# Will this change to a Trainium2 kernel pass its check?

The kernel runs 3 model parts in a row (qwen306, citri, f5) on the 8 cores of one Trainium2 chip. It is written with Tile and Bass and kept as a source tree under src/, which a build step joins into one file. The check builds it, runs it in the instruction-level simulator with the race detector on, and compares the outputs with a reference. The source before the change passes.

## The change

~~~diff
--- a/src/citri/output.py
+++ b/src/citri/output.py
@@ -1,13 +1,12 @@
 from src.citri import plan
 from src.citri.config import D, KD, OWN, T
-from src.common import exchange, turn
+from src.common import turn
 from src.common.base import BF16, P
 def run(ctx):
-    nc, y1 = ctx.nc, ctx.kept["y1T"]
-    whole = ctx.kept["y1_whole"] = nc.dram_tensor("y1_whole", [T, D], BF16)
+    y1 = ctx.kept["y1T"]
     t = ctx.bank("y1_turned", [OWN, KD, P], BF16, 2)
     turn.blocks(ctx, t, [y1[:, k, :] for k in range(KD)])
     mine = ctx.sb("y1_rows", [OWN, KD, P], BF16, plan.NAT)
     turn.evacuate(ctx, False, mine, t)
-    exchange.to_first(ctx, whole[:, :], [(0, OWN, mine.rearrange("t k d -> t (k d)"))])
+    ctx.kept["to_first"].send(ctx.outs[1], [T, D], [(0, OWN, mine.rearrange("t k d -> t (k d)"))])
 
--- a/src/common/exchange.py
+++ b/src/common/exchange.py
@@ -1,5 +1,5 @@
 from concourse.replica_groups import get_cc_xor_peer_info
-from src.common.base import CORES, ENG
+from src.common.base import BF16, CORES, ENG
 ALL = [list(range(CORES))]
 def _send(ctx, recv, send, **pattern):
     with ctx.tc.collective(replica_groups=ALL, shared_outs=[recv], sems=1) as cc:
@@ -10,28 +10,51 @@
     _send(ctx, recv, send, rearrange=pattern)
 def gather(ctx, recv, send, pattern="R p f -> S p R f"):
     _send(ctx, recv, send, repeat=pattern)
-def to_first(ctx, whole, parts):
-    tc = ctx.tc
-    for first, rows, tile in parts:
-        ctx.nc.gpsimd.dma_start(out=whole[first : first + rows, :], in_=tile)
-    with tc.collective(replica_groups=ALL, shared_outs=[whole], sems=1, stream="out") as cc:
-        (sem,) = cc.sems
-        for arm in tc.SwitchCoreId([ENG.Pool]):
+class ToFirst:
+    def __init__(self, ctx):
+        self.ctx, self.sem, self.total, self.pairs = ctx, ctx.tc.alloc_semaphore("rows_arrived", fresh=True), {}, []
+        self.count, self.flag = 0, ctx.tc.alloc_semaphore("rows_flag")
+    def peer(self, arm, rank):
+        return get_cc_xor_peer_info(arm.logical - arm.logical % CORES + rank, rank, node_id_4=arm.node_id_4)
+    def send(self, out, shape, parts):
+        nc, name = self.ctx.nc, f"rows{self.count}"
+        self.count += 1
+        whole, own = (nc.dram_tensor(f"{name}_{n}", shape, BF16) for n in ("whole", "own"))
+        self.pairs.append((out, whole, own, [(first, rows) for first, rows, _ in parts]))
+        for first, rows, tile in parts:
+            nc.sync.dma_start(out=own[first : first + rows, :], in_=tile)
+        for arm in self.ctx.tc.SwitchCoreId([ENG.Pool]):
             rank = arm.logical % CORES
-            to_0 = lambda r: get_cc_xor_peer_info(arm.logical - rank + r, r, node_id_4=arm.node_id_4)
             if rank == 0:
-                cc.wait_entry_barrier(synchronizes=[whole])
-                total = sum(to_0(r).peer_dma_mask.bit_count() for r in range(1, CORES))
-                cc.wait_inc(sem, total * len(parts), acquire=[whole])
+                masks = [self.peer(arm, r).peer_dma_mask for r in range(1, CORES)]
+                self.total[int(arm)] = self.total.get(int(arm), 0) + sum(m.bit_count() for m in masks) * len(parts)
                 continue
-            peer = to_0(rank)
+            peer = self.peer(arm, rank)
             for first, rows, tile in parts:
-                out = whole[first + rows * rank : first + rows * (rank + 1), :]
-                where = dict(pid=peer.peer_pid, routing_id=peer.peer_routing_id, dma_engine_mask=peer.peer_dma_mask)
-                cc.remote_dma(out, tile, remote_sem=sem, **where)
-def store(ctx, pairs):
-    for arm in ctx.tc.SwitchCoreId([ENG.SP]):
-        if arm.logical % CORES == 0:
-            for out, whole in pairs:
-                ctx.nc.sync.dma_start(out=out[:, :], in_=whole[:, :])
+                nc.gpsimd.remote_dma(
+                    whole[first + rows * rank : first + rows * (rank + 1), :],
+                    tile,
+                    remote_sem=self.sem,
+                    local_sem=None,
+                    pid=peer.peer_pid,
+                    routing_id=peer.peer_routing_id,
+                    dma_engine_mask=peer.peer_dma_mask,
+                )
+    def store(self):
+        tc, nc, whole = self.ctx.tc, self.ctx.nc, [pair[1] for pair in self.pairs]
+        with tc.tile_critical(name=f"rows_arrived{self.count}", done={(self.flag, 1): [w[:, :] for w in whole]}):
+            nc.sync.clobber_nop([nc.sync.lower_ap(w[:, :]) for w in whole])
+            for arm in nc.sync.switch_core_id():
+                if arm.logical % CORES == 0:
+                    nc.sync.wait_ge(self.sem, self.total[int(arm)])
+            nc.sync.nop().then_inc(self.flag, 1)
+        for arm in tc.SwitchCoreId([ENG.SP]):
+            if arm.logical % CORES:
+                continue
+            for out, whole, own, parts in self.pairs:
+                for first, rows in parts:
+                    nc.sync.dma_start(out=out[first : first + rows, :], in_=own[first : first + rows, :])
+                    rest = slice(first + rows, first + CORES * rows)
+                    nc.sync.dma_start(out=out[rest, :], in_=whole[rest, :])
+        self.pairs = []
 
--- a/src/f5/ffn.py
+++ b/src/f5/ffn.py
@@ -1,4 +1,4 @@
-from src.common import exchange, pipeline, turn
+from src.common import pipeline, turn
 from src.common.base import ACT, ALU, BF16, F32, P
 from src.common.stream import column_blocks, row_blocks
 from src.f5 import plan
@@ -36,12 +36,10 @@
                 self.ctx.stream.done(f"{name}{j}")
         return gated(self.ctx, "f5_y2", self.out, self.ctx.kept["mod"][5], start, BF16, plan.Y2)
 def output(ctx, y2):
-    nc = ctx.nc
-    whole = nc.dram_tensor("y2_whole", [T, D], BF16)
     t = ctx.bank("y2_turned", [OWN, KD, P], BF16, 1)
     turn.blocks(ctx, t, [y2[:, k, :] for k in range(KD)])
     mine = ctx.sb("y2_rows", [OWN, KD, P], BF16, plan.NAT)
-    nc.vector.tensor_copy(mine, t)
-    exchange.to_first(ctx, whole[:, :], [(0, OWN, mine.rearrange("t k d -> t (k d)"))])
-    exchange.store(ctx, [(ctx.outs[2], whole)])
+    ctx.nc.vector.tensor_copy(mine, t)
+    ctx.kept["to_first"].send(ctx.outs[2], [T, D], [(0, OWN, mine.rearrange("t k d -> t (k d)"))])
+    ctx.kept["to_first"].store()
 
--- a/src/qwen/output.py
+++ b/src/qwen/output.py
@@ -1,16 +1,14 @@
-from src.common import exchange, turn
+from src.common import turn
 from src.common.base import BF16, P
 from src.qwen import plan
 from src.qwen.config import CITRI, D, FRONT, HALO, KD, SPLIT, T
 def run(ctx):
-    nc, y0 = ctx.nc, ctx.kept["y0T"]
-    whole = ctx.kept["y0_whole"] = nc.dram_tensor("y0_whole", [T, D], BF16)
-    parts = []
+    y0, parts = ctx.kept["y0T"], []
     for b, (name, col, n, at, row) in enumerate((("front", 0, FRONT, plan.Y0F, 0), ("citri", FRONT + HALO, CITRI, plan.Y0C, SPLIT))):
         t = ctx.bank(f"y0_{name}_turned", [n, KD, P], BF16, 2 + b)
         turn.blocks(ctx, t, [y0[:, k, col : col + n] for k in range(KD)])
         mine = ctx.sb(f"y0_{name}", [n, KD, P], BF16, at)
         turn.evacuate(ctx, b == 0, mine, t)
         parts.append((row, n, mine.rearrange("t k d -> t (k d)")))
-    exchange.to_first(ctx, whole[:, :], parts)
+    ctx.kept["to_first"].send(ctx.outs[0], [T, D], parts)
 
--- a/src/schedule.py
+++ b/src/schedule.py
@@ -24,6 +24,7 @@
     arena.close()
 def start(ctx):
     kept = ctx.kept
+    kept["to_first"] = exchange.ToFirst(ctx)
     load.start(ctx)
     consts.build(ctx)
     act.use(ctx, act.EXP)
@@ -66,6 +67,6 @@
     send = f5_attention.Attention(ctx).run()
     recv = ctx.sb("f5_mix_recv", [P, 8, 64], BF16, fplan.MIXR)
     exchange.scatter(ctx, recv, send.rearrange("p (s t) -> p s t", s=8))
-    exchange.store(ctx, [(ctx.outs[0], kept["y0_whole"]), (ctx.outs[1], kept["y1_whole"])])
+    kept["to_first"].store()
     f5_ffn.output(ctx, f5_ffn.Ffn(ctx, *f5_oproj.run(ctx, recv, base)).run())
 
~~~

## Review

The change replaces the collective in src/common/exchange.py by a raw semaphore shared by three sends. What entry barrier and wait ordered the remote writes in the old exchange.py before the change?

~~~text
$ cat -n src/common/exchange.py | sed -n '1,60p'
1	from concourse.replica_groups import get_cc_xor_peer_info
2	from src.common.base import CORES, ENG
3	ALL = [list(range(CORES))]
4	def _send(ctx, recv, send, **pattern):
5	    with ctx.tc.collective(replica_groups=ALL, shared_outs=[recv], sems=1) as cc:
6	        (sem,) = cc.sems
7	        inc = cc.remote_dma_broadcast_einops(recv, send, remote_sem=sem, **pattern)
8	        cc.wait_inc(sem, inc, acquire=[recv])
9	def scatter(ctx, recv, send, pattern="R p S f -> S p R f"):
10	    _send(ctx, recv, send, rearrange=pattern)
11	def gather(ctx, recv, send, pattern="R p f -> S p R f"):
12	    _send(ctx, recv, send, repeat=pattern)
13	def to_first(ctx, whole, parts):
14	    tc = ctx.tc
15	    for first, rows, tile in parts:
16	        ctx.nc.gpsimd.dma_start(out=whole[first : first + rows, :], in_=tile)
17	    with tc.collective(replica_groups=ALL, shared_outs=[whole], sems=1, stream="out") as cc:
18	        (sem,) = cc.sems
19	        for arm in tc.SwitchCoreId([ENG.Pool]):
20	            rank = arm.logical % CORES
21	            to_0 = lambda r: get_cc_xor_peer_info(arm.logical - rank + r, r, node_id_4=arm.node_id_4)
22	            if rank == 0:
23	                cc.wait_entry_barrier(synchronizes=[whole])
24	                total = sum(to_0(r).peer_dma_mask.bit_count() for r in range(1, CORES))
25	                cc.wait_inc(sem, total * len(parts), acquire=[whole])
26	                continue
27	            peer = to_0(rank)
28	            for first, rows, tile in parts:
29	                out = whole[first + rows * rank : first + rows * (rank + 1), :]
30	                where = dict(pid=peer.peer_pid, routing_id=peer.peer_routing_id, dma_engine_mask=peer.peer_dma_mask)
31	                cc.remote_dma(out, tile, remote_sem=sem, **where)
32	def store(ctx, pairs):
33	    for arm in ctx.tc.SwitchCoreId([ENG.SP]):
34	        if arm.logical % CORES == 0:
35	            for out, whole in pairs:
36	                ctx.nc.sync.dma_start(out=out[:, :], in_=whole[:, :])
~~~

Lines 17 to 31 showed an entry barrier on rank 0 and an acquiring wait_inc for each send; the change drops both. In what order do the three sends and the two stores stand in src/schedule.py?

~~~text
$ cat -n src/schedule.py | sed -n '1,75p'
1	from src.citri import blocks, taps
2	from src.citri import ffn as citri_ffn
3	from src.citri import output as y1_output
4	from src.common import act, consts, exchange
5	from src.common.arena import RING_SLOTS, Arena
6	from src.common.base import P, BF16, Ctx
7	from src.common.pipeline import merge, spread
8	from src.common.stream import Stream
9	from src.f5 import attention as f5_attention
10	from src.f5 import enter, mod, prepare
11	from src.f5 import ffn as f5_ffn
12	from src.f5 import oproj as f5_oproj
13	from src.f5 import plan as fplan
14	from src.qwen import attention, load, mlp, oproj, output, qkv
15	def run(tc, ins, outs):
16	    arena = Arena(tc)
17	    ctx = Ctx(tc, ins, outs, arena)
18	    ctx.stream = Stream(ctx)
19	    with tc.manual_schedule():
20	        start(ctx)
21	        qwen(ctx)
22	        citri(ctx)
23	        f5(ctx)
24	    arena.close()
25	def start(ctx):
26	    kept = ctx.kept
27	    load.start(ctx)
28	    consts.build(ctx)
29	    act.use(ctx, act.EXP)
30	    ctx.stream.add(mod.loads(ctx) + oproj.loads(ctx) + mlp.loads(ctx))
31	    ctx.stream.add(citri_ffn.loads(ctx, 0) + prepare.loads(ctx) + citri_ffn.loads(ctx, 1))
32	    ctx.stream.add(f5_oproj.loads(ctx) + f5_ffn.loads(ctx))
33	    for b in range(2):
34	        taps.load(ctx, b)
35	    mod.load(ctx)
36	    ctx.stream.start(8)
37	    kept["vec"].turn(7)
38	    load.gain_rows(ctx)
39	    load.tables(ctx, ctx.nc.gpsimd, slice(4, 8))
40	    consts.flags(ctx)
41	def qwen(ctx):
42	    heads = qkv.Qkv(ctx)
43	    vectors = [lambda: taps.vectors(ctx, 0), lambda: taps.vectors(ctx, 1), lambda: mod.vectors(ctx), lambda: mod.condition(ctx)]
44	    heads.run(spread(vectors, 7))
45	    qkv.keep_own(ctx)
46	    ctx.stream.start(RING_SLOTS)
47	    build = taps.matrices(ctx, 0) + taps.matrices(ctx, 1)
48	    mixes = attention.Attention(ctx).run(merge({3: [lambda: mod.run(ctx)]}, spread(build, 0, each=5)))
49	    prepare.load(ctx)
50	    oproj.run(ctx, mixes)
51	    mlp.Mlp(ctx).run({8: [lambda: prepare.widen(ctx)], 10: [lambda: mod.columns(ctx)]}, {0: [lambda: prepare.tables(ctx)]})
52	def citri(ctx):
53	    def first_wait():
54	        output.run(ctx)
55	        taps.biases(ctx, 1)
56	        prepare.weights(ctx)
57	        taps.gains(ctx, 1)
58	    blocks.first(ctx, ctx.kept["y0T"][:, :6, 48:], first_wait)
59	    blocks.second(ctx, lambda: prepare.up_bias(ctx))
60	def f5(ctx):
61	    kept = ctx.kept
62	    enter.run(ctx)
63	    y1_output.run(ctx)
64	    enter.residual(ctx)
65	    base = f5_oproj.gate_base(ctx, "f5_x1", kept["mod"][2], kept["f5_xr"], kept["f5"]["b_o"])
66	    send = f5_attention.Attention(ctx).run()
67	    recv = ctx.sb("f5_mix_recv", [P, 8, 64], BF16, fplan.MIXR)
68	    exchange.scatter(ctx, recv, send.rearrange("p (s t) -> p s t", s=8))
69	    exchange.store(ctx, [(ctx.outs[0], kept["y0_whole"]), (ctx.outs[1], kept["y1_whole"])])
70	    f5_ffn.output(ctx, f5_ffn.Ffn(ctx, *f5_oproj.run(ctx, recv, base)).run())
~~~

Lines 47 to 70 showed y0 and y1 sent before the first store, and y2 sent inside f5_ffn.output. Hazards: y2 increments meeting the first wait, the reused flag threshold 1, send tiles overwritten without local_sem, and the dropped entry barrier. Where does lib/concourse define remote_dma, alloc_semaphore, tile_critical and clobber_nop?

~~~text
$ grep -rnE 'def (remote_dma|alloc_semaphore|tile_critical|clobber_nop|switch_core_id|SwitchCoreId|collective|wait_entry_barrier|wait_inc|lower_ap)\b' lib/concourse
(library or docs, not printed)
~~~

The grep pointed to tile_rust.pyi lines 734 and 849, bass_core_rust.pyi line 242 and tile.py line 1108. Where do the docs describe done, fresh and local_sem?

~~~text
$ grep -rnE 'done=|`done`|fresh=True|local_sem|tile_critical\(' docs
(library or docs, not printed)
~~~

The docs grep pointed to 02-tile.md lines 118 to 160; thresholds in done count from the section entry, so flag value 1 may serve twice. What do the section rules say of a semaphore listed in done?

~~~text
$ cat -n docs/trainium-docs/programming-models/02-tile.md | sed -n '114,168p'
(library or docs, not printed)
~~~

Line 157 of 02-tile.md has Tile keep the count of a semaphore listed in done until the context closes; rows_arrived is unlisted in done. Which of the kernel's duties, from line 166, covers remote increments?

~~~text
$ cat -n docs/trainium-docs/programming-models/02-tile.md | sed -n '166,186p'
(library or docs, not printed)
~~~

Line 174 of 02-tile.md, among the kernel's duties for sections with done=, asks for a handshake in the body to order increments from other cores, because the count of an earlier section does not hold them back. The docs lines did not say how the simulator judges a wait that y2 increments might meet early. Where in lib/concourse is the race detector described for semaphores and remote writes?

~~~text
$ grep -rnE '[Ss]emaphore race|race detector|RaceDetector|race_detect|SemaphoreRace' lib/concourse
(library or docs, not printed)
~~~

The first lib grep pointed to remote_dma at tile.py line 1108 for the collective form. What did the collective give the old sends for source release, in lines 1105 to 1184?

~~~text
$ cat -n lib/concourse/tile.py | sed -n '1105,1184p'
(library or docs, not printed)
~~~

Lines 1119 to 1132 of tile.py pass local_sem=None to gpsimd.remote_dma when the caller names no local_sem, and say that in this case Tile assigns the completing semaphore. Next is the y2 send inside f5_ffn.output. Does any handshake stand before it in f5/ffn.py?

~~~text
$ cat -n src/f5/ffn.py | sed -n '1,48p'
1	from src.common import exchange, pipeline, turn
2	from src.common.base import ACT, ALU, BF16, F32, P
3	from src.common.stream import column_blocks, row_blocks
4	from src.f5 import plan
5	from src.f5.config import D, FT, KD, OWN, T
6	from src.f5.oproj import factor, gate_base, gated
7	def loads(ctx):
8	    return column_blocks("f5up", ctx.ins["f5_w_up"], 512) + row_blocks("f5down", ctx.ins["f5_w_down"], 4)
9	class Ffn:
10	    def __init__(self, ctx, x1, c, h):
11	        self.ctx, self.x1, self.c, self.h, self.banks, self.rstd = ctx, x1, c, h, {}, None
12	        self.hid = ctx.sb("f5_hid", [P, FT, OWN], BF16, plan.HID)
13	        self.out = ctx.bank("f5_down", [P, KD, OWN], F32, 0)
14	    def project(self, m):
15	        w, cols = self.ctx.stream.take(f"f5up{m // 4}"), slice(P * (m % 4), P * (m % 4) + P)
16	        ps = self.banks[m] = self.ctx.bank(f"f5_up{m}", [P, OWN], F32, 3 + m % 4)
17	        for k in range(KD):
18	            self.ctx.nc.tensor.matmul(ps, w[:, k, cols], self.h[:, k, :], start=k == 0, stop=k == KD - 1)
19	        if m == 1:
20	            self.rstd = factor(self.ctx, self.c)
21	    def activate(self, m):
22	        nc, bias = self.ctx.nc, self.ctx.kept["f5_up_bias"]
23	        t = self.ctx.sb(f"f5_up_n{m}", [P, OWN], F32, plan.UP + 256 * (m % 4))
24	        nc.vector.tensor_tensor(t, self.banks.pop(m), self.rstd, ALU.mult)
25	        nc.scalar.activation(self.hid[:, m, :], t, ACT.Gelu_apprx_tanh, bias=bias[:, m : m + 1])
26	    def accumulate(self, m):
27	        w = self.ctx.stream.take(f"f5down{m // 4}")
28	        for n in range(KD):
29	            lhs, first = w[:, m % 4, P * n : P * n + P], m == 0 and n == 0
30	            self.ctx.nc.tensor.matmul(self.out[:, n, :], lhs, self.hid[:, m, :], start=first, stop=m == FT - 1, skip_group_check=True)
31	    def run(self):
32	        start = gate_base(self.ctx, "f5_y2", self.ctx.kept["mod"][5], self.x1, self.ctx.kept["f5"]["b_down"])
33	        pipeline.run(FT, [(0, self.project), (2, self.activate), (3, self.accumulate)])
34	        for name in ("f5up", "f5down"):
35	            for j in range(4):
36	                self.ctx.stream.done(f"{name}{j}")
37	        return gated(self.ctx, "f5_y2", self.out, self.ctx.kept["mod"][5], start, BF16, plan.Y2)
38	def output(ctx, y2):
39	    nc = ctx.nc
40	    whole = nc.dram_tensor("y2_whole", [T, D], BF16)
41	    t = ctx.bank("y2_turned", [OWN, KD, P], BF16, 1)
42	    turn.blocks(ctx, t, [y2[:, k, :] for k in range(KD)])
43	    mine = ctx.sb("y2_rows", [OWN, KD, P], BF16, plan.NAT)
44	    nc.vector.tensor_copy(mine, t)
45	    exchange.to_first(ctx, whole[:, :], [(0, OWN, mine.rearrange("t k d -> t (k d)"))])
46	    exchange.store(ctx, [(ctx.outs[2], whole)])
~~~

Lines 38 to 46 of f5/ffn.py showed no handshake before the y2 send. The race detector grep pointed to race_detector.pyi lines 42 and 112. When does the detector call a semaphore wait racy?

~~~text
$ cat -n lib/concourse/race_detector.pyi | sed -n '1,80p'
(library or docs, not printed)
~~~

Lines 41 to 79 of race_detector.pyi showed that a remote DMA carries its sender's clock, not the rule for a racy wait. Next hazard: the SP wait of rank 0 blocks its queue. What else does src issue on nc.sync?

~~~text
$ grep -rnE 'nc\.sync|ENG\.SP|\.sync\b' src
src/citri/taps.py:10:    nc.sync.dma_start(out=w_sq, in_=ins[f"citri_w_sq{b}"][:, :].rearrange("(k p) n -> p k n", p=P))
src/citri/taps.py:12:    nc.sync.dma_start(out=w_ex[:SQ, :], in_=ins[f"citri_w_ex{b}"][:, :])
src/citri/taps.py:13:    nc.sync.dma_start(out=w_ex[SQ:, :], in_=ins[f"citri_b_ex{b}"][:].unsqueeze(0))
src/citri/taps.py:15:    nc.sync.dma_start(out=b_sq, in_=ins[f"citri_b_sq{b}"][:].unsqueeze(1))
src/qwen/load.py:7:    ctx.nc.sync.dma_start(out=tile, in_=ctx.ins["qwen306_x"][P * i : P * i + P, :])
src/qwen/load.py:23:        nc.sync.dma_start(out=raw[:, i], in_=ins[f"qwen306_{name}"][:, :].rearrange("(i p) d -> p i d", p=P))
src/qwen/load.py:25:        nc.sync.dma_start(out=gains[:, i, :], in_=ins[f"qwen306_g_{name}"][:].partition_broadcast(P))
src/common/stream.py:15:                self.ctx.nc.sync.dma_start(out=tile if cols is None else tile[:, :, cols], in_=src)
src/common/vectors.py:16:            ctx.nc.sync.dma_start(out=self.rows[first : first + count, :], in_=src)
src/common/exchange.py:33:    for arm in ctx.tc.SwitchCoreId([ENG.SP]):
src/common/exchange.py:36:                ctx.nc.sync.dma_start(out=out[:, :], in_=whole[:, :])
src/f5/prepare.py:9:        nc.sync.dma_start(out=raw, in_=ctx.ins[f"f5_{name}"][:, :].rearrange("(i p) d -> p i d", p=P))
~~~

The list shows weight streams of stream.py line 15 on nc.sync, all of it local work. Which lines of tile.py speak of semaphores for sends whose increments can overtake a wait?

~~~text
$ grep -rnE 'overtak|too early|early|earlier collective|later collective|next collective|ahead of|exit barrier|same semaphore|own semaphore' lib/concourse/tile.py
(library or docs, not printed)
~~~

The grep over tile.py pointed to lines 370 to 373, which speak of kept semaphores; rows_arrived is none. The detector's exact rule was not shown; a report is likely. Does the check on the changed kernel end in a semaphore race?

## Verdict

1. The change gives the three row sends one shared semaphore, rows_arrived, with cumulative totals, in place of a collective with its own sem, entry barrier and acquiring wait (exchange.py lines 17 to 31).
2. Flag threshold 1 in both sections is closed: 02-tile.md line 147 counts from the section entry.
3. Source tiles: tile.py lines 1119 to 1132 pass local_sem=None to gpsimd.remote_dma when the caller names no local_sem, and say that in this case Tile assigns the completing semaphore. The raw form likely gets it too; this stays open.
4. SP blocking: src issues loads and streams there, while the awaited y0 and y1 sends stand before the scatter (schedule.py lines 54 to 69). A deadlock is unlikely.
5. The risk that weighs most: the first store waits for the y0 plus y1 total on rank 0, and y2 adds to the same semaphore. The scatter at line 68 shows that ranks issued y1, not that y1 landed or that rank 0's SP passed its wait. No handshake stands between it and the y2 send (ffn.py lines 38 to 46). A y2 increment from one rank can stand in for another rank's y1.
6. In the detector a remote DMA carries its sender's clock, and the detector likely reports this as a semaphore race; its exact rule was not read.

Forecast: semaphore race.

## The check

~~~text
tile_stack_qwen306_citri_f5.py: 37 modules, 1317 lines
E   concourse.bass_interp.WorkerRaceCondition: Worker process crashed during simulation: 1 (exit code 1)
E   Worker 1 raised bass_rust.SemaphoreRace: core 4 (I-6311) increments semaphore 101:rows_arrived from 240 to 248 and is ordered neither after SP (I-4907)'s wait for it >= 240 nor after core 5 (I-2732) (incremented it to 8), core 5 (I-2733) (incremented it to 16), core 4 (I-2730) (incremented it to 24), core 4 (I-2731) (incremented it to 32), core 7 (I-2728) (incremented it to 40), core 7 (I-2729) (incremented it to 48), core 2 (I-2736) (incremented it to 64), core 2 (I-2737) (incremented it to 80), core 6 (I-2726) (incremented it to 88), core 6 (I-2727) (incremented it to 96), core 3 (I-2738) (incremented it to 112), core 3 (I-2739) (incremented it to 128), core 1 (I-2734) (incremented it to 144), core 1 (I-2735) (incremented it to 160), core 3 (I-4242) (incremented it to 176), core 6 (I-4236) (incremented it to 184), core 1 (I-4240) (incremented it to 200), core 7 (I-4237) (incremented it to 208), core 5 (I-4239) (incremented it to 216), core 4 (I-4238) (incremented it to 224), core 2 (I-4241) (incremented it to 240), which that wait counted: on hardware it may land first and be w
1 failed
~~~

## Finding the cause

The run ended in a SemaphoreRace on rows_arrived: core 4's increment from 240 to 248 is unordered with SP's wait for 240. At which lines of the changed exchange.py are the semaphore, the total and the list of pairs set and emptied?

~~~text
$ cat -n src/common/exchange.py | sed -n '13,62p'
13	class ToFirst:
14	    def __init__(self, ctx):
15	        self.ctx, self.sem, self.total, self.pairs = ctx, ctx.tc.alloc_semaphore("rows_arrived", fresh=True), {}, []
16	        self.count, self.flag = 0, ctx.tc.alloc_semaphore("rows_flag")
17	    def peer(self, arm, rank):
18	        return get_cc_xor_peer_info(arm.logical - arm.logical % CORES + rank, rank, node_id_4=arm.node_id_4)
19	    def send(self, out, shape, parts):
20	        nc, name = self.ctx.nc, f"rows{self.count}"
21	        self.count += 1
22	        whole, own = (nc.dram_tensor(f"{name}_{n}", shape, BF16) for n in ("whole", "own"))
23	        self.pairs.append((out, whole, own, [(first, rows) for first, rows, _ in parts]))
24	        for first, rows, tile in parts:
25	            nc.sync.dma_start(out=own[first : first + rows, :], in_=tile)
26	        for arm in self.ctx.tc.SwitchCoreId([ENG.Pool]):
27	            rank = arm.logical % CORES
28	            if rank == 0:
29	                masks = [self.peer(arm, r).peer_dma_mask for r in range(1, CORES)]
30	                self.total[int(arm)] = self.total.get(int(arm), 0) + sum(m.bit_count() for m in masks) * len(parts)
31	                continue
32	            peer = self.peer(arm, rank)
33	            for first, rows, tile in parts:
34	                nc.gpsimd.remote_dma(
35	                    whole[first + rows * rank : first + rows * (rank + 1), :],
36	                    tile,
37	                    remote_sem=self.sem,
38	                    local_sem=None,
39	                    pid=peer.peer_pid,
40	                    routing_id=peer.peer_routing_id,
41	                    dma_engine_mask=peer.peer_dma_mask,
42	                )
43	    def store(self):
44	        tc, nc, whole = self.ctx.tc, self.ctx.nc, [pair[1] for pair in self.pairs]
45	        with tc.tile_critical(name=f"rows_arrived{self.count}", done={(self.flag, 1): [w[:, :] for w in whole]}):
46	            nc.sync.clobber_nop([nc.sync.lower_ap(w[:, :]) for w in whole])
47	            for arm in nc.sync.switch_core_id():
48	                if arm.logical % CORES == 0:
49	                    nc.sync.wait_ge(self.sem, self.total[int(arm)])
50	            nc.sync.nop().then_inc(self.flag, 1)
51	        for arm in tc.SwitchCoreId([ENG.SP]):
52	            if arm.logical % CORES:
53	                continue
54	            for out, whole, own, parts in self.pairs:
55	                for first, rows in parts:
56	                    nc.sync.dma_start(out=out[first : first + rows, :], in_=own[first : first + rows, :])
57	                    rest = slice(first + rows, first + CORES * rows)
58	                    nc.sync.dma_start(out=out[rest, :], in_=whole[rest, :])
59	        self.pairs = []
~~~

Line 15 of exchange.py sets one semaphore and one total for the whole kernel, and line 59 empties just the list of pairs after a store. This patch gives each store its own fresh semaphore and total, taken at its first send. Does the check accept it?

The message names rows_arrived: core 4's I-6311 raises it from 240 to 248, unordered with rank 0's SP wait for 240 (I-4907) and with the 21 increments that wait counted: 14 up to 160, then 7 up to 240. By these counts they are likely y0 (two parts) and y1 (one part), and I-6311 is the y2 send. Line 15 of src/common/exchange.py allocates one semaphore for all three sends, line 30 keeps adding to one total, and the first store waits for 240 at line 49. The y2 send of a fast core can land before another core's y1 rows, so that the wait passes while rows are missing. Line 15 of the change set this off; before, each to_first opened its own collective with an entry barrier.

~~~diff
--- a/src/common/exchange.py
+++ b/src/common/exchange.py
@@ -12,13 +12,16 @@
     _send(ctx, recv, send, repeat=pattern)
 class ToFirst:
     def __init__(self, ctx):
-        self.ctx, self.sem, self.total, self.pairs = ctx, ctx.tc.alloc_semaphore("rows_arrived", fresh=True), {}, []
+        self.ctx, self.pairs = ctx, []
+        self.sems = [ctx.tc.alloc_semaphore(f"rows_arrived{n}", fresh=True) for n in range(2)]
         self.count, self.flag = 0, ctx.tc.alloc_semaphore("rows_flag")
     def peer(self, arm, rank):
         return get_cc_xor_peer_info(arm.logical - arm.logical % CORES + rank, rank, node_id_4=arm.node_id_4)
     def send(self, out, shape, parts):
         nc, name = self.ctx.nc, f"rows{self.count}"
         self.count += 1
+        if not self.pairs:
+            self.sem, self.total = self.sems.pop(0), {}
         whole, own = (nc.dram_tensor(f"{name}_{n}", shape, BF16) for n in ("whole", "own"))
         self.pairs.append((out, whole, own, [(first, rows) for first, rows, _ in parts]))
         for first, rows, tile in parts:
~~~

The check likely passes: y0 and y1 raise the first semaphore to 240 and the first wait counts all of them, while y2 raises the second one to 80, which the second wait counts in full. A second fault behind the reported one, such as a data race on the row buffers, remains possible.

~~~text
tile_stack_qwen306_citri_f5.py: 37 modules, 1320 lines
Relative error of output 0 in the simulator: 2.938e-03
Relative error of output 1 in the simulator: 3.540e-03
Relative error of output 2 in the simulator: 4.477e-03
1 passed
~~~

The fix was run again with one part left out at a time (lines of the changed kernel):
- src/common/exchange.py:15: needed; without it: E   AttributeError: 'common_exchange__ToFirst' object has no attribute 'sems'. Did you mean: 'sem'?
- src/common/exchange.py:22: needed; without it: E   AttributeError: 'common_exchange__ToFirst' object has no attribute 'sem'. Did you mean: 'sems'?

## Why

In src/common/exchange.py the changed ToFirst allocated one semaphore, rows_arrived, for the y0, y1 and y2 sends, and rank 0's first store waited on SP for the running total, 240. The check raised SemaphoreRace: core 4's increment from 240 to 248 was ordered neither after that wait nor after the 21 increments it counted. Core 4 appears three times among those 21; it sends y0 in two parts and y1 in one, so its fourth increment is y2's. With a fresh semaphore and total for each store the check passed, without the entry barrier being restored.

Carry away: the kernel failed where a later store's send raised, unordered, the semaphore of an earlier store's wait, and held with a semaphore per store or, originally, a collective per send.

Read before the verdict: src/common/exchange.py:1-60, src/schedule.py:1-75, docs/trainium-docs/programming-models/02-tile.md:114-168, docs/trainium-docs/programming-models/02-tile.md:166-186, lib/concourse/tile.py:1105-1184, src/f5/ffn.py:1-48, lib/concourse/race_detector.pyi:1-80.
